# Will this change to a Trainium2 kernel pass its check?

The kernel runs 4 model parts in a row (deberta, vae, musicgen, opt350) on the 8 cores of one Trainium2 chip. It is written with Tile and Bass and kept as a source tree under src/, which a build step joins into one file. The check builds it, runs it in the instruction-level simulator with the race detector on, and compares the outputs with a reference. The source before the change passes.

## The change

~~~diff
--- a/src/musicgen/layer.py
+++ b/src/musicgen/layer.py
@@ -21,17 +21,18 @@
         else:
             nc.vector.tensor_scalar_mul(t[:], ps, scale)
         return t
+    def prepare(self):
+        nc = self.env.nc
+        self.weights.cols.turn()
+        self.mask, self.pick = self.buf("mask"), self.buf("pick")
+        causal_mask(self.env, self.mask, MASKED)
+        nc.gpsimd.memset(self.pick[:], 0.0)
+        nc.gpsimd.affine_select(out=self.pick[:], in_=self.pick[:], pattern=[[-1, NEXT]], compare_op=ALU.not_equal, fill=0.125, base=NEXT - T, channel_multiplier=1)
     def source(self):
-        env, nc = self.env, self.env.nc
-        self.weights.cols.turn()
+        env = self.env
         memt = transposed(env, self.buf("memT"), self.weights.mem, DM)
         self.ckt = self._copy("ckT", columns_product(env, self.w["ck"], memt, KM, T))
         self.cv = self._copy("cv", rows_product(env, self.w["cv"], memt, KM, T))
-        self.mask = self.buf("mask")
-        causal_mask(env, self.mask, MASKED)
-        self.pick = self.buf("pick")
-        nc.gpsimd.memset(self.pick[:], 0.0)
-        nc.gpsimd.affine_select(out=self.pick[:], in_=self.pick[:], pattern=[[-1, NEXT]], compare_op=ALU.not_equal, fill=0.125, base=NEXT - T, channel_multiplier=1)
     def take(self, odd_rows):
         mine, self.got = self.buf("mine"), self.buf("got")
         x = Spread(self.env, self.got[:], 64)
@@ -50,14 +51,16 @@
             normalize(self.env, halves[0], mean, rs, t[:, HALVES[0]])
         gained_transpose(self.env, t, T, KD // times, cols[f"g_{norm}"], cols[f"b_{norm}"], ht, times)
         return ht
-    def _add_output(self, weight, mt, x, name, warm):
+    def _add_output(self, weight, mt, x, name, meanwhile):
         env, nc = self.env, self.env.nc
         self.x.gather(self.all[:], mt[:])
         self.x.close()
         banks = [env.banks("a") for _ in HALVES]
         for ps, half in zip(banks, x):
             nc.tensor.matmul(ps[:], lhsT=env.consts.ident[:], rhs=half, start=True, stop=False)
-        env.consts.warm(env, warm)
+        env.tc.no_sync_barrier()
+        meanwhile()
+        env.tc.no_sync_barrier()
         y, stats = self.buf(name), RowStats(env, T, 2)
         for h, (ps, at) in enumerate(zip(banks, HALVES)):
             for r in range(KD):
@@ -66,7 +69,7 @@
         for ps, at in zip(banks, HALVES):
             nc.scalar.copy(out=y[:, at], in_=ps[:])
         return y, stats, [ps[:] for ps in banks]
-    def self_attention(self, warm):
+    def self_attention(self, meanwhile):
         env = self.env
         self._open()
         stats = RowStats(env, T, 1)
@@ -76,15 +79,15 @@
         kt = self._copy("kT", columns_product(env, self.w["k"], ht, KD, T), act=True)
         v = self._copy("v", rows_product(env, self.w["v"], ht, KD, T), act=True)
         mt = two_heads(env, self.buf, qt, kt, v, self.mask)
-        self.y, self.stats, self.ps = self._add_output("o", mt, (self.got[:], self.got[:]), "x1", warm)
-    def cross_attention(self, warm):
+        self.y, self.stats, self.ps = self._add_output("o", mt, (self.got[:], self.got[:]), "x1", meanwhile)
+    def cross_attention(self, meanwhile):
         env = self.env
         self._open()
         ht = self._transposed(self.stats, self.ps, "c")
         qt = self._copy("qT", columns_product(env, self.w["cq"], ht, KD, T), -SCALE)
         mt = two_heads(env, self.buf, qt, self.ckt, self.cv)
         env.nc.scalar.preload_act_table(ACT.Gelu_apprx_tanh)
-        self.y, self.stats, self.ps = self._add_output("co", mt, [self.y[:, at] for at in HALVES], "x2", warm)
+        self.y, self.stats, self.ps = self._add_output("co", mt, [self.y[:, at] for at in HALVES], "x2", meanwhile)
     def mlp(self):
         env, nc = self.env, self.env.nc
         self.parts24, part = self.buf("parts24"), self.buf("part24")
--- a/src/musicgen/plan.py
+++ b/src/musicgen/plan.py
@@ -3,7 +3,7 @@
 from src.musicgen.config import D, DM, KD, KF, KM, OWN_D, OWN_FF, T
 BUFFERS = [
     Buf("m_vec", (128,), BF, "v1", "m1"),
-    Buf("m_vecT", (48,), F32, "m1", "m3"),
+    Buf("m_vecT", (48,), F32, "v3", "m3"),
     Buf("m_mem", (DM,), BF, "v1", "m1"),
     Buf("m_memT", (KM, T), BF, "m1", "m1"),
     *(Buf(f"m_w_{n}", (KM, OWN_D), BF, "v1", "m1") for n in ("ck", "cv")),
@@ -15,7 +15,7 @@
     Buf("m_w_co", (KD, D), BF, "d_mlp", "m2"),
     Buf("m_w_up", (KD, OWN_FF), BF, "v3", "m3"),
     Buf("m_w_down", (KF, D), BF, "v3", "o2"),
-    Buf("m_mask", (T,), BF, "m1", "m1"),
+    Buf("m_mask", (T,), BF, "v3", "m1"),
     Buf("m_mine", (512,), BF, "v3", "m1"),
     Buf("m_got", (512,), BF, "v3", "m1"),
     Buf("m_x1", (D,), BF, "m1", "m2"),
@@ -27,11 +27,11 @@
     *(Buf(f"m_{n}", (2, T), BF, "m1", "m2") for n in ("pb", "pT")),
     Buf("m_all", (8, T), BF, "m1", "m2", 2),
     Buf("m_hid", (KF, T), BF, "m3", "o2"),
-    Buf("m_pick", (24,), BF, "m1", "m3"),
+    Buf("m_pick", (24,), BF, "v3", "m3"),
     Buf("m_part24", (KD * 24,), BF, "m3", "m3"),
     Buf("m_parts24", (8, KD * 24), BF, "m2", "o1"),
-    Buf("m_part", (D,), BF, "o1", "o2"),
-    Buf("m_parts", (8, OWN_D), BF, "o1", "o2"),
+    Buf("m_part", (D,), BF, "m3", "o2"),
+    Buf("m_parts", (8, OWN_D), BF, "m3", "o2"),
     Buf("m_own", (OWN_D,), BF, "o1", "o2"),
     Buf("m_y", (D,), BF, "o1", "o2"),
 ]
--- a/src/opt350/layer.py
+++ b/src/opt350/layer.py
@@ -56,7 +56,7 @@
         x.gather(got[:], mt[:])
         x.close()
         ps, self.x1 = self._start(self.xt, 0), self.buf("x1")
-        fill()
+        self.env.consts.warm(env, 3)
         self._norm(self._tiles("o", got, KD, KD, ps), "a", self.x1)
     def mlp(self, fill):
         env, nc = self.env, self.env.nc
--- a/src/schedule.py
+++ b/src/schedule.py
@@ -79,23 +79,30 @@
     y0_main = d.collect(d.main)
     v.attention(rest.step)
     m.take(v.odd_rows)
+    m.prepare()
     rest.drain()
     v.all_rows()
     y0_main.store()
-    m.source()
     hold(m.got[:])
     o.weights.output()
-    m.self_attention(9)
+    def first_wait():
+        m.source()
+        env.consts.warm(env, 4)
+    def second_wait():
+        o.keys()
+        env.consts.warm(env, 3)
+    m.self_attention(first_wait)
     y0_rest = d.collect(d.rest)
     hold(m.all[:])
     o.weights.mlp()
-    m.cross_attention(9)
+    m.cross_attention(second_wait)
     y0_rest.store()
     y1_all = v.collect()
     m.mlp()
-    o.keys()
+    rest.add(m.output())
+    rest.step(1)
     y1_all.store()
-    rest.add(m.output())
     o.attention(m.parts24, rest.step)
     o.mlp(rest.step)
+    rest.drain()
 
~~~

## Review

The diff moves m.source, o.keys and the start of the m.output work, and widens several lifetimes in src/musicgen/plan.py. In which order do the phases run in src/schedule.py, and what is rest?

~~~text
$ cat -n src/schedule.py | sed -n '1,80p'
1	from concourse.bass import MemoryType
2	from src.common.arena import Arena, Banks
3	from src.common.consts import Consts, buffers
4	from src.common.stream import Stream
5	from src.common.weave import Filler
6	from src.deberta import layer as deberta
7	from src.deberta.config import MAIN0, T
8	from src.deberta.plan import BUFFERS as DEBERTA
9	from src.musicgen import layer as musicgen
10	from src.musicgen.plan import BUFFERS as MUSICGEN
11	from src.opt350 import layer as opt350
12	from src.opt350.plan import BUFFERS as OPT350
13	from src.stages import STAGES
14	from src.vae import layer as vae
15	from src.vae.config import HALO, KC, OWN
16	from src.vae.plan import BUFFERS as VAE
17	SMALL_SLOTS = 4
18	ARENA_BYTES = 188 * 1024
19	ROLES = {
20	    "t": (0, 1, 2),
21	    "o": (2, 1, 1),
22	    "sb": (3, 1, 1),
23	    "sa": (4, 2, 2),
24	    "a": (2, 1, 2),
25	    "g": (2, 1, 1),
26	    "r": (3, 1, 1),
27	    "m": (4, 1, 4),
28	    "w": (4, 1, 4),
29	}
30	def run_all(env):
31	    tc = env.tc
32	    with (
33	        tc.tile_pool(name="small", bufs=SMALL_SLOTS) as small,
34	        tc.tile_pool(name="arena", bufs=1) as arena,
35	        tc.tile_pool(name="banks", bufs=1, space=MemoryType.PSUM) as banks,
36	        tc.manual_schedule(),
37	    ):
38	        env.small_pool = small
39	        env.arena = Arena(env, arena, [*buffers(STAGES[0], STAGES[-1]), *DEBERTA, *VAE, *MUSICGEN, *OPT350], STAGES, ARENA_BYTES)
40	        env.banks = Banks(banks, ROLES)
41	        stages(env)
42	def stages(env):
43	    d, v, m, o = deberta.Layer(env), vae.Layer(env), musicgen.Layer(env), opt350.Layer(env)
44	    env.stream = Stream(env)
45	    d.load_first()
46	    env.consts = Consts(env)
47	    env.consts.warm(env, 8)
48	    hold = env.stream.hold
49	    d.project()
50	    d.attend()
51	    hold(d.mix_main[:])
52	    v.w.convs()
53	    v.w.projections()
54	    m.weights.outputs()
55	    d.main.attention_output(d.mix_main, d.own_main)
56	    v.prepare()
57	    d.main.up()
58	    rest = Filler(env.tc)
59	    rest.add(d.rest.attention_output(d.mix_rest, d.own_rest))
60	    d.main.down(rest.step)
61	    rest.drain()
62	    v.w.turn()
63	    v.share_first(d.main.t, d.cols["g_m"], d.cols["b_m"])
64	    rest.add(d.rest.mlp())
65	    d.main.result(v.xh[:, :, HALO : HALO + OWN], KC)
66	    rest.step(2)
67	    hold(v.got[:8])
68	    m.weights.source()
69	    v.first(rest.step)
70	    rest.step(2)
71	    hold(v.got[:8])
72	    m.weights.projections()
73	    v.second(rest.step)
74	    rest.add(v.w.turn_keys(), first=True)
75	    rest.step(5)
76	    hold(v.all[:])
77	    m.weights.mlp()
78	    o.weights.early()
79	    y0_main = d.collect(d.main)
80	    v.attention(rest.step)
~~~

schedule.py lines 42 to 80 gave the phase order up to v.attention, the diff shows m.take after it, and rest is one Filler whose work may be stepped or drained. The diff edits Buf lifetimes and what runs while _add_output holds its banks, and line 2 names src/common/arena.py. How are bytes and PSUM banks placed there?

~~~text
$ cat -n src/common/arena.py | sed -n '1,80p'
1	from concourse import mybir
2	from src.common.env import F32
3	ALIGN = 32
4	class Buf:
5	    def __init__(self, name, cols, dtype, first, last, bufs=1):
6	        self.name, self.cols, self.dtype, self.bufs = name, tuple(cols), dtype, bufs
7	        self.first, self.last = first, last
8	        n = mybir.dt.size(dtype)
9	        for c in self.cols:
10	            n *= c
11	        self.slot = -(-n // ALIGN) * ALIGN
12	        self.size = self.slot * bufs
13	def place(bufs, stages, limit):
14	    at = {s: i for i, s in enumerate(stages)}
15	    span = {b.name: (at[b.first], at[b.last]) for b in bufs}
16	    assert len(span) == len(bufs), "two buffers share a name"
17	    order = sorted(bufs, key=lambda b: (-(b.size * (1 + span[b.name][1] - span[b.name][0])), -b.size, b.name))
18	    placed, offsets = [], {}
19	    for b in order:
20	        lo, hi = span[b.name]
21	        busy = sorted((o, o + n) for o, n, l, h in placed if l <= hi and lo <= h)
22	        offset = 0
23	        for a, z in busy:
24	            if a - offset >= b.size:
25	                break
26	            offset = max(offset, z)
27	        assert offset + b.size <= limit, f"no room for {b.name}: {b.size} bytes from {offset}, limit {limit}"
28	        placed.append((offset, b.size, lo, hi))
29	        offsets[b.name] = offset
30	    return offsets
31	def peaks(bufs, stages):
32	    at = {s: i for i, s in enumerate(stages)}
33	    return {s: sum(b.size for b in bufs if at[b.first] <= i <= at[b.last]) for i, s in enumerate(stages)}
34	class Arena:
35	    def __init__(self, env, pool, bufs, stages, limit):
36	        self.pool, self.env = pool, env
37	        self.bufs = {b.name: b for b in bufs}
38	        self.offsets = place(bufs, stages, limit)
39	        self.top = max(self.offsets[b.name] + b.size for b in bufs)
40	    def __call__(self, name):
41	        b = self.bufs[name]
42	        return self.pool.tile([128, *b.cols], b.dtype, name=name, offset=self.offsets[name], bufs=b.bufs)
43	class Banks:
44	    BANK = 2048
45	    def __init__(self, pool, roles):
46	        self.pool, self.roles = pool, roles
47	    def __call__(self, role, dtype=F32, cols=None):
48	        first, width, slots = self.roles[role]
49	        cols = cols or width * self.BANK // mybir.dt.size(dtype)
50	        return self.pool.tile([128, cols], dtype, name=f"ps_{role}", tag=f"ps_{role}", offset=first * self.BANK, bufs=slots)
~~~

schedule.py lines 5 and 58 showed rest as Filler(env.tc) from src/common/weave.py, and left open what step and drain do. The diff moves the add of m.output ahead of y1_all.store and steps it once there. Does step with a count run whole pieces, and what does drain do?

~~~text
$ cat -n src/common/weave.py | sed -n '1,60p'
1	PE, ANY = "pe", "any"
2	class Filler:
3	    def __init__(self, tc):
4	        self.tc, self.queue, self.kind = tc, [], None
5	    def add(self, pieces, first=False):
6	        self.queue.insert(0 if first else len(self.queue), [pieces, next(pieces)])
7	    def step(self, n=1, kind=ANY):
8	        self.tc.no_sync_barrier()
9	        while n > 0 and self.queue and (kind == ANY or self.queue[0][1] == PE):
10	            n -= 1
11	            self.queue[0][1] = next(self.queue[0][0], None)
12	            if self.queue[0][1] is None:
13	                self.queue.pop(0)
14	        self.tc.no_sync_barrier()
15	    def drain(self):
16	        self.step(1 << 30)
~~~

schedule.py lines 42 to 80 did not show the bodies of the musicgen phases. The diff changes src/musicgen/layer.py around source, prepare, _add_output and the two attention phases. Which tiles, banks and engines do the phases up to self_attention use in the old source?

~~~text
$ cat -n src/musicgen/layer.py | sed -n '1,80p'
1	from src.common.env import ACT, ALU
2	from src.common.exchange import Exchange, Spread
3	from src.common.heads import causal_mask, two_heads
4	from src.common.norms import RowStats, gained_transpose, normalize, normalize_halves
5	from src.common.products import columns_product, rows_product, sum_parts, transposed
6	from src.common.weave import ANY
7	from src.musicgen.config import D, DM, EPS, KD, KF, KM, MASKED, OWN_D, SCALE, T
8	from src.musicgen.weights import Weights
9	NEXT = 24
10	HALVES = (slice(0, 512), slice(512, 1024))
11	class Layer:
12	    def __init__(self, env):
13	        self.env, self.weights = env, Weights(env)
14	        self.w, self.buf = self.weights.w, lambda n: env.arena(f"m_{n}")
15	    def _copy(self, name, ps, scale=None, act=False):
16	        t, nc = self.buf(name), self.env.nc
17	        if act:
18	            nc.scalar.activation(out=t[:], in_=ps, func=ACT.Copy, scale=scale or 1.0)
19	        elif scale is None:
20	            nc.vector.tensor_copy(out=t[:], in_=ps)
21	        else:
22	            nc.vector.tensor_scalar_mul(t[:], ps, scale)
23	        return t
24	    def source(self):
25	        env, nc = self.env, self.env.nc
26	        self.weights.cols.turn()
27	        memt = transposed(env, self.buf("memT"), self.weights.mem, DM)
28	        self.ckt = self._copy("ckT", columns_product(env, self.w["ck"], memt, KM, T))
29	        self.cv = self._copy("cv", rows_product(env, self.w["cv"], memt, KM, T))
30	        self.mask = self.buf("mask")
31	        causal_mask(env, self.mask, MASKED)
32	        self.pick = self.buf("pick")
33	        nc.gpsimd.memset(self.pick[:], 0.0)
34	        nc.gpsimd.affine_select(out=self.pick[:], in_=self.pick[:], pattern=[[-1, NEXT]], compare_op=ALU.not_equal, fill=0.125, base=NEXT - T, channel_multiplier=1)
35	    def take(self, odd_rows):
36	        mine, self.got = self.buf("mine"), self.buf("got")
37	        x = Spread(self.env, self.got[:], 64)
38	        odd_rows(mine[:64, :])
39	        x.send(mine[:64, :])
40	    def _open(self):
41	        self.all = self.buf("all")
42	        self.x = Exchange(self.env, [self.all[:]])
43	    def _transposed(self, stats, halves, norm, times=1):
44	        mean, rs = stats.finish(EPS)
45	        self.env.consts.warm(self.env, 4)
46	        t, ht, cols = self.buf("t"), self.buf("hT"), self.weights.cols
47	        if times == 1:
48	            normalize_halves(self.env, halves, mean, rs, [t[:, at] for at in HALVES])
49	        else:
50	            normalize(self.env, halves[0], mean, rs, t[:, HALVES[0]])
51	        gained_transpose(self.env, t, T, KD // times, cols[f"g_{norm}"], cols[f"b_{norm}"], ht, times)
52	        return ht
53	    def _add_output(self, weight, mt, x, name, warm):
54	        env, nc = self.env, self.env.nc
55	        self.x.gather(self.all[:], mt[:])
56	        self.x.close()
57	        banks = [env.banks("a") for _ in HALVES]
58	        for ps, half in zip(banks, x):
59	            nc.tensor.matmul(ps[:], lhsT=env.consts.ident[:], rhs=half, start=True, stop=False)
60	        env.consts.warm(env, warm)
61	        y, stats = self.buf(name), RowStats(env, T, 2)
62	        for h, (ps, at) in enumerate(zip(banks, HALVES)):
63	            for r in range(KD):
64	                nc.tensor.matmul(ps[:], lhsT=self.all[:, r, :], rhs=self.w[weight][:, r, at], start=False, stop=r == KD - 1)
65	            stats.add(h, ps[:])
66	        for ps, at in zip(banks, HALVES):
67	            nc.scalar.copy(out=y[:, at], in_=ps[:])
68	        return y, stats, [ps[:] for ps in banks]
69	    def self_attention(self, warm):
70	        env = self.env
71	        self._open()
72	        stats = RowStats(env, T, 1)
73	        stats.add(0, self.got[:])
74	        ht = self._transposed(stats, [self.got[:]], "a", 2)
75	        qt = self._copy("qT", columns_product(env, self.w["q"], ht, KD, T), -SCALE)
76	        kt = self._copy("kT", columns_product(env, self.w["k"], ht, KD, T), act=True)
77	        v = self._copy("v", rows_product(env, self.w["v"], ht, KD, T), act=True)
78	        mt = two_heads(env, self.buf, qt, kt, v, self.mask)
79	        self.y, self.stats, self.ps = self._add_output("o", mt, (self.got[:], self.got[:]), "x1", warm)
80	    def cross_attention(self, warm):
~~~

arena.py showed bytes shared only between disjoint stage ranges, and schedule.py role "a" on banks 2 and 3, and roles "o", "g", "r" and "sb" also starting there. Hazards: work placed in _add_output may need banks 2 or 3 while both are held; moved tiles may overlap others; an exchange count may be met by another sender. Which code asks for which role?

~~~text
$ grep -rnE 'banks\(|banks,|env\.banks|^def |semaphore|no_sync_barrier|STAGES' src/common
src/common/products.py:2:def transposed(env, out, x, cols, rows=128):
src/common/products.py:4:    ps = env.banks("t", BF, n * rows)
src/common/products.py:9:def columns_product(env, w, ht, steps, n, cols=slice(0, 128), ps=None):
src/common/products.py:10:    ps = ps if ps is not None else env.banks("m")[:, :n]
src/common/products.py:14:def rows_product(env, w, ht, steps, n, cols=slice(0, 128), ps=None):
src/common/products.py:15:    ps = ps if ps is not None else env.banks("m")[:n, : cols.stop - cols.start]
src/common/products.py:19:def sum_parts(env, parts, cols):
src/common/products.py:20:    ps = env.banks("m")[:, :cols]
src/common/arena.py:13:def place(bufs, stages, limit):
src/common/arena.py:31:def peaks(bufs, stages):
src/common/stream.py:6:        self.sems = [env.tc.alloc_semaphore(f"load_{i}") for i in range(RING)]
src/common/stream.py:19:def rows_first(env, name, ap, queue=None):
src/common/stream.py:42:        ps = env.banks("t", BF, 128)
src/common/counters.py:3:        self.sem, self.n, self.seen = tc.alloc_semaphore(name), 0, {}
src/common/counters.py:12:def done(counters, tiles, early=()):
src/common/routes.py:14:def arms(tc):
src/common/weave.py:8:        self.tc.no_sync_barrier()
src/common/weave.py:14:        self.tc.no_sync_barrier()
src/common/consts.py:9:def rank_table():
src/common/consts.py:21:def make_flip(nc, t):
src/common/consts.py:45:        ps = env.banks("w")
src/common/consts.py:50:def buffers(first, last):
src/common/env.py:8:def whole(t):
src/common/heads.py:3:def causal_mask(env, t, value):
src/common/heads.py:7:def two_heads(env, buf, qt, kt, v, mask=None):
src/common/heads.py:12:        lo, ps = slice(E * h, E * (h + 1)), env.banks("m")
src/common/heads.py:24:    tp = env.banks("t", BF, 256)
src/common/heads.py:28:    o = env.banks("m")
src/common/norms.py:2:def rsqrt(env, v, cols, out=None):
src/common/norms.py:19:def normalize(env, x, mean, rs, out):
src/common/norms.py:21:def normalize_halves(env, halves, mean, rs, outs):
src/common/norms.py:27:def gained_transpose(env, t, rows, tiles, gain, bias, out, times=1):
src/common/norms.py:30:    parts = [(env.banks("t", BF, n * rows), lo, n) for lo, n in ((0, cut), (cut, tiles - cut))]
src/common/norms.py:52:        ps = env.banks("m")[:, :n]
src/common/norms.py:63:        ps = env.banks("m")[:n, 0:1]
src/common/norms.py:73:        ps = env.banks("m")[:, :n]
~~~

The weave file showed that step advances generator pieces between two no_sync_barriers and that drain does so until empty; layer.py showed that _add_output holds two "a" banks over the moved work. The diff puts o.keys there. Which tiles does o.keys use, and where does o.attention open its exchange?

~~~text
$ cat -n src/opt350/layer.py | sed -n '1,80p'
1	from src.common.env import ALU, BF
2	from src.common.exchange import Exchange
3	from src.common.norms import ColumnNorm
4	from src.common.products import columns_product, sum_parts
5	from src.opt350.attention import attend, constants, transpose_keys
6	from src.opt350.config import B, D, E, EPS, KD, KF, SCALE
7	from src.opt350.weights import Weights
8	def spread(v, tiles):
9	    return v.unsqueeze(2).to_broadcast([128, tiles, B])
10	class Layer:
11	    def __init__(self, env):
12	        self.env, self.weights = env, Weights(env)
13	        self.w, self.buf = self.weights.w, lambda n: env.arena(f"o_{n}")
14	    def keys(self):
15	        self.v = self.weights.v
16	        self.v.turn()
17	        self.kt = transpose_keys(self.env, self.weights.kp)
18	        self.tables = constants(self.env)
19	        self.qb = self.buf("qb")
20	        self.env.nc.gpsimd.memset(self.qb[:], 0.0)
21	    def _new_token(self, name, w, bias):
22	        t = self.buf(name)
23	        ps = columns_product(self.env, self.w[w], self.xt, KD, B)
24	        self.env.nc.vector.tensor_scalar(out=t[:], in0=ps, scalar1=self.v[bias], scalar2=None, op0=ALU.add)
25	        return t
26	    def _queries(self):
27	        ps = columns_product(self.env, self.w["q"], self.xt, KD, B)
28	        for h in range(2):
29	            at = slice(E * h, E * (h + 1))
30	            self.env.nc.vector.tensor_scalar(out=self.qb[at, :, h], in0=ps[at, :], scalar1=self.v["b_q"][at, :], scalar2=-SCALE, op0=ALU.add, op1=ALU.mult)
31	    def _start(self, x, row):
32	        nc, ps = self.env.nc, self.env.banks("a")
33	        for n in range(KD):
34	            at = ps[:, B * n : B * (n + 1)]
35	            nc.tensor.matmul(at, lhsT=self.weights.rows[0:1, row, 128 * n : 128 * (n + 1)], rhs=self.env.consts.row[0:1, :B], start=n == 0, stop=False)
36	            nc.tensor.matmul(at, lhsT=self.env.consts.ident[:], rhs=x[:, n, :], start=False, stop=False)
37	        return ps
38	    def _tiles(self, w, x, steps, tiles, ps=None):
39	        first, ps = ps is None, self.env.banks("a") if ps is None else ps
40	        for n in range(tiles):
41	            for k in range(steps):
42	                start, stop = first and n == k == 0, (n, k) == (tiles - 1, steps - 1)
43	                self.env.nc.tensor.matmul(ps[:, B * n : B * (n + 1)], lhsT=self.w[w][:, k, 128 * n : 128 * (n + 1)], rhs=x[:, k, :], start=start, stop=stop)
44	        return ps[:, : tiles * B].rearrange("p (k b) -> p k b", k=tiles)
45	    def _norm(self, z, norm, out):
46	        n = ColumnNorm(self.env, z, KD, B, EPS, self.buf("c"), self.buf("w"))
47	        n.run(self.v[f"g_{norm}"], self.v[f"b_{norm}"], out[:])
48	    def attention(self, parts, fill):
49	        env, nc = self.env, self.env.nc
50	        self.xt, got = self.buf("xT"), self.buf("all")
51	        x = Exchange(env, [got[:]])
52	        nc.vector.tensor_copy(out=self.xt[:].rearrange("p k b -> p (k b)"), in_=sum_parts(env, parts, KD * B))
53	        self._queries()
54	        kn, vn = self._new_token("kn", "k", "b_k"), self._new_token("vn", "v", "b_v")
55	        mt = attend(env, self.tables, self.qb, kn, vn, self.kt, self.weights.vp)
56	        x.gather(got[:], mt[:])
57	        x.close()
58	        ps, self.x1 = self._start(self.xt, 0), self.buf("x1")
59	        fill()
60	        self._norm(self._tiles("o", got, KD, KD, ps), "a", self.x1)
61	    def mlp(self, fill):
62	        env, nc = self.env, self.env.nc
63	        up, hid, part, parts = self.buf("u"), self.buf("hid"), self.buf("part"), self.buf("parts")
64	        x = Exchange(env, [parts[:]])
65	        nc.vector.tensor_add(out=up[:], in0=self._tiles("up", self.x1, KD, KF), in1=spread(self.v["b_up"], KF))
66	        nc.vector.tensor_scalar_max(hid[:], up[:], 0.0)
67	        nc.vector.tensor_copy(out=part[:].rearrange("p (k b) -> p k b", k=KD), in_=self._tiles("down", hid, KF, KD))
68	        x.gather(parts[:], part[:])
69	        x.close()
70	        ps = self._start(self.x1, 1)
71	        fill()
72	        for r in range(8):
73	            nc.tensor.matmul(ps[:, : KD * B], lhsT=env.consts.ident[:], rhs=parts[:, r, :], start=False, stop=r == 7)
74	        yt, y = self.buf("yT"), self.buf("y")
75	        self._norm(ps[:, : KD * B].rearrange("p (k b) -> p k b", k=KD), "m", yt)
76	        fill()
77	        ps = env.banks("t", BF, D)
78	        for k in range(KD):
79	            nc.tensor.transpose(ps[:B, 128 * k : 128 * (k + 1)], yt[:, k, :], env.consts.ident[:])
80	        nc.vector.tensor_copy(out=y[:B, :], in_=ps[:B, :])
~~~

Those musicgen lines showed phases up to self_attention. The diff steps the first piece of m.output before o.attention and widens m_part and m_parts to m3. Which pieces does output yield, and which tiles and exchange does each piece use?

~~~text
$ cat -n src/musicgen/layer.py | sed -n '80,140p'
80	    def cross_attention(self, warm):
81	        env = self.env
82	        self._open()
83	        ht = self._transposed(self.stats, self.ps, "c")
84	        qt = self._copy("qT", columns_product(env, self.w["cq"], ht, KD, T), -SCALE)
85	        mt = two_heads(env, self.buf, qt, self.ckt, self.cv)
86	        env.nc.scalar.preload_act_table(ACT.Gelu_apprx_tanh)
87	        self.y, self.stats, self.ps = self._add_output("co", mt, [self.y[:, at] for at in HALVES], "x2", warm)
88	    def mlp(self):
89	        env, nc = self.env, self.env.nc
90	        self.parts24, part = self.buf("parts24"), self.buf("part24")
91	        x = Exchange(env, [self.parts24[:]])
92	        ht = self._transposed(self.stats, self.ps, "m")
93	        self.hid, sums = self.buf("hid"), env.banks("g")
94	        for n in range(KD):
95	            nc.tensor.matmul(sums[:, NEXT * n : NEXT * (n + 1)], lhsT=self.y[:, 128 * n : 128 * (n + 1)], rhs=self.pick[:], start=n == 0, stop=False)
96	        for f0 in (0, 2):
97	            ps = env.banks("m")
98	            for f in (f0, f0 + 1):
99	                columns_product(env, self.w["up"], ht, KD, T, slice(128 * f, 128 * (f + 1)), ps[:, T * (f - f0) : T * (f - f0 + 1)])
100	            nc.scalar.activation(out=self.hid[:, f0 : f0 + 2, :].rearrange("p f t -> p (f t)"), in_=ps[:, : 2 * T], func=ACT.Gelu_apprx_tanh)
101	        nc.scalar.preload_act_table(ACT.Exp)
102	        for n in range(KD):
103	            for f in range(KF):
104	                nc.tensor.matmul(sums[:, NEXT * n : NEXT * (n + 1)], lhsT=self.w["down"][:, f, 128 * n : 128 * (n + 1)], rhs=self.hid[:, f, T - NEXT : T], start=False, stop=n == KD - 1 and f == KF - 1)
105	        nc.vector.tensor_copy(out=part[:], in_=sums[:, : KD * NEXT])
106	        x.gather(self.parts24[:], part[:])
107	        x.close()
108	    def output(self):
109	        env, nc = self.env, self.env.nc
110	        yield ANY
111	        part, parts = self.buf("part"), self.buf("parts")
112	        x = Exchange(env, [parts[:]], stream="y2")
113	        for at in HALVES:
114	            ps = rows_product(env, self.w["down"], self.hid, KF, T, at)
115	            nc.vector.scalar_tensor_tensor(out=part[:, at], in0=self.y[:, at], scalar=0.125, in1=ps, op0=ALU.mult, op1=ALU.add)
116	        x.scatter(parts[:], part[:])
117	        x.close()
118	        yield ANY
119	        out = self.buf("y")
120	        full = out[:].rearrange("p (r c) -> p r c", r=8)
121	        x = Exchange(env, [full], stream="y2")
122	        own = self._copy("own", sum_parts(env, parts, OWN_D))
123	        x.gather(full, own[:])
124	        x.close()
125	        yield ANY
126	        nc.sync.dma_start(out=env.outs[2], in_=out[:])
~~~

The arena lines left open which other buffers share bytes with the musicgen ones; the diff changes m_vecT, m_mask, m_pick, m_part and m_parts. What are the full lifetimes in src/musicgen/plan.py, including m_memT and the weights?

~~~text
$ cat -n src/musicgen/plan.py | sed -n '1,40p'
1	from src.common.arena import Buf
2	from src.common.env import BF, F32
3	from src.musicgen.config import D, DM, KD, KF, KM, OWN_D, OWN_FF, T
4	BUFFERS = [
5	    Buf("m_vec", (128,), BF, "v1", "m1"),
6	    Buf("m_vecT", (48,), F32, "m1", "m3"),
7	    Buf("m_mem", (DM,), BF, "v1", "m1"),
8	    Buf("m_memT", (KM, T), BF, "m1", "m1"),
9	    *(Buf(f"m_w_{n}", (KM, OWN_D), BF, "v1", "m1") for n in ("ck", "cv")),
10	    Buf("m_ckT", (T,), BF, "m1", "m2"),
11	    Buf("m_cv", (OWN_D,), BF, "m1", "m2"),
12	    *(Buf(f"m_w_{n}", (KD, OWN_D), BF, "v2", "m1") for n in "qkv"),
13	    Buf("m_w_cq", (KD, OWN_D), BF, "v2", "m2"),
14	    Buf("m_w_o", (KD, D), BF, "d_mlp", "m1"),
15	    Buf("m_w_co", (KD, D), BF, "d_mlp", "m2"),
16	    Buf("m_w_up", (KD, OWN_FF), BF, "v3", "m3"),
17	    Buf("m_w_down", (KF, D), BF, "v3", "o2"),
18	    Buf("m_mask", (T,), BF, "m1", "m1"),
19	    Buf("m_mine", (512,), BF, "v3", "m1"),
20	    Buf("m_got", (512,), BF, "v3", "m1"),
21	    Buf("m_x1", (D,), BF, "m1", "m2"),
22	    Buf("m_x2", (D,), BF, "m2", "o2"),
23	    Buf("m_t", (D,), BF, "m1", "m3"),
24	    Buf("m_hT", (KD, T), BF, "m1", "m3"),
25	    *(Buf(f"m_{n}", (T,), BF, "m1", "m2") for n in ("qT", "kT", "v", "mixT")),
26	    Buf("m_p", (2, T), F32, "m1", "m2"),
27	    *(Buf(f"m_{n}", (2, T), BF, "m1", "m2") for n in ("pb", "pT")),
28	    Buf("m_all", (8, T), BF, "m1", "m2", 2),
29	    Buf("m_hid", (KF, T), BF, "m3", "o2"),
30	    Buf("m_pick", (24,), BF, "m1", "m3"),
31	    Buf("m_part24", (KD * 24,), BF, "m3", "m3"),
32	    Buf("m_parts24", (8, KD * 24), BF, "m2", "o1"),
33	    Buf("m_part", (D,), BF, "o1", "o2"),
34	    Buf("m_parts", (8, OWN_D), BF, "o1", "o2"),
35	    Buf("m_own", (OWN_D,), BF, "o1", "o2"),
36	    Buf("m_y", (D,), BF, "o1", "o2"),
37	]
~~~

The grep and layer lines showed source products on role "m" (banks 4 to 7) and transposes on "t" (0 and 1), away from "a"; output is unchanged but now starts before o.attention. Still open: bytes of tiles that o.keys now makes in m2, and bytes of rest work drained after m.prepare. Which stages do the other plans give these buffers?

~~~text
$ grep -rnE 'Buf\(f?"[^m].*"(v2|v3|m1|m2|m3|o1)"|STAGES *=|^ +"v3"|= *\(?\[?"d_' src
src/opt350/plan.py:6:    Buf("o_vec", (128,), BF, "v3", "m3"),
src/opt350/plan.py:7:    Buf("o_vecT", (56,), F32, "m2", "o2"),
src/opt350/plan.py:8:    *(Buf(f"o_w_{n}", (KD, 128), BF, "v3", "o1") for n in "qkv"),
src/opt350/plan.py:9:    Buf("o_kp", (B, 2 * E), BF, "v3", "m3"),
src/opt350/plan.py:10:    Buf("o_vp", (B, 2 * E), BF, "v3", "o1"),
src/opt350/plan.py:11:    Buf("o_kT", (B, S), BF, "m2", "o1"),
src/opt350/plan.py:12:    Buf("o_w_o", (KD, D), BF, "m1", "o1"),
src/opt350/plan.py:13:    Buf("o_w_up", (KD, OWN_FF), BF, "m2", "o2"),
src/opt350/plan.py:14:    Buf("o_w_down", (KF, D), BF, "m2", "o2"),
src/opt350/plan.py:15:    Buf("o_unfold", (B,), F32, "m2", "o1"),
src/opt350/plan.py:16:    Buf("o_ramp", (B,), F32, "m2", "o1"),
src/opt350/plan.py:17:    Buf("o_heads", (2, E), F32, "m2", "o1"),
src/opt350/plan.py:18:    Buf("o_xT", (KD, B), BF, "o1", "o1"),
src/opt350/plan.py:19:    *(Buf(f"o_{n}", (B,), F32, "o1", "o1") for n in ("kn", "vn", "new")),
src/opt350/plan.py:20:    Buf("o_qb", (B, 2), BF, "m2", "o1"),
src/opt350/plan.py:21:    Buf("o_rows", (2, D), BF, "m2", "o2"),
src/opt350/plan.py:22:    Buf("o_sT", (BH,), F32, "o1", "o1"),
src/opt350/plan.py:23:    Buf("o_sn", (B, 2), F32, "o1", "o1"),
src/opt350/plan.py:24:    *(Buf(f"o_{n}", (S + 1,), F32, "o1", "o1") for n in ("p", "pn")),
src/opt350/plan.py:25:    Buf("o_pT", (BH,), BF, "o1", "o1"),
src/opt350/plan.py:26:    Buf("o_last", (128,), F32, "o1", "o1"),
src/opt350/plan.py:27:    Buf("o_mixT", (B,), BF, "o1", "o1"),
src/opt350/plan.py:28:    Buf("o_all", (8, B), BF, "m3", "o1"),
src/opt350/plan.py:29:    Buf("o_c", (KD, B), F32, "o1", "o2"),
src/opt350/plan.py:30:    Buf("o_w", (KD, B), BF, "o1", "o2"),
src/opt350/plan.py:31:    Buf("o_x1", (KD, B), BF, "o1", "o2"),
src/opt350/plan.py:35:    Buf("o_parts", (8, KD * B), BF, "o1", "o2"),
src/stages.py:1:STAGES = ("d_in", "d_att", "d_mlp", "v1", "v2", "v3", "m1", "m2", "m3", "o1", "o2")
src/deberta/plan.py:34:    Buf("d_up", (KD, KF * 128), BF, "d_in", "v2"),
src/deberta/plan.py:35:    Buf("d_down", (KF, D), BF, "d_in", "v3"),
src/deberta/plan.py:37:    Buf("d_vec2T", (60,), F32, "d_att", "v3"),
src/deberta/plan.py:42:    Buf("dm_y", (D,), BF, "v1", "v3"),
src/deberta/plan.py:43:    *(Buf(f"dr_{n}", (KD, OWN_REST), t, "d_mlp", "v3") for n, t in (("z", F32), ("c", F32), ("w", BF), ("x1T", BF), ("yT", BF))),
src/deberta/plan.py:44:    Buf("dr_hid", (KF, OWN_REST), BF, "v1", "v3"),
src/deberta/plan.py:45:    Buf("dr_y", (D,), BF, "v2", "m1"),
src/vae/plan.py:6:    Buf("v_vecT", (52,), F32, "d_mlp", "v3"),
src/vae/plan.py:8:    *(Buf(f"v_w_c2_{j}", (KC, C), BF, "d_att", "v2") for j in range(3)),
src/vae/plan.py:9:    Buf("v_w_k", (KC, C), BF, "d_mlp", "v2"),
src/vae/plan.py:10:    *(Buf(f"v_w_{n}", (KC, C), BF, "d_mlp", "v3") for n in "qvo"),
src/vae/plan.py:11:    Buf("v_half", (4 * KC,), F32, "d_mlp", "v3"),
(66 lines in all)
~~~

The grep (cut at 40 of 66) put the keys tiles o_vecT, o_kT, o_unfold, o_ramp, o_heads and o_qb in m2. d_up ends at v2, d_down and the listed dr_ tiles at v3 except dr_y, which lasts to m1, while m.prepare writes before rest.drain. Which rest pieces read d_up?

~~~text
$ cat -n src/deberta/rest.py | sed -n '10,75p'
10	        self.env, self.w, self.cols, self.buf = env, w, cols, lambda n: env.arena(f"dr_{n}")
11	    def _evacuate(self, ps, z, bias):
12	        b = self.cols[bias].unsqueeze(2).to_broadcast([128, KD, N])
13	        self.env.nc.vector.tensor_add(out=z[:], in0=ps[:, : KD * N].rearrange("p (k t) -> p k t", k=KD), in1=b)
14	    def _norm(self, z, which, out):
15	        norm = ColumnNorm(self.env, z, KD, N, EPS, self.buf("c"), self.buf("w"))
16	        norm.cast()
17	        yield ANY
18	        norm.center()
19	        yield ANY
20	        norm.root(self.cols[f"g_{which}"])
21	        yield ANY
22	        norm.scale(self.cols[f"b_{which}"], out[:])
23	    def _product(self, ps, j, terms):
24	        for i, (lhs, rhs) in enumerate(terms):
25	            self.env.nc.tensor.matmul(ps[:, N * j : N * (j + 1)], lhsT=lhs, rhs=rhs, start=i == 0, stop=i == len(terms) - 1)
26	    def attention_output(self, mix, x):
27	        w, ident, ps = self.w["wo"], self.env.consts.ident, self.env.banks("m")
28	        for j in range(KD):
29	            if j % 2 == 0:
30	                yield PE
31	            self._product(ps, j, [(x[:N, at(j)], ident[:N, :N]), *((w[:, r, at(j)], mix[:, r, :]) for r in range(8))])
32	        yield ANY
33	        z, self.x1 = self.buf("z"), self.buf("x1T")
34	        self._evacuate(ps, z, "b_o")
35	        yield from self._norm(z, "a", self.x1)
36	    def mlp(self):
37	        env, nc, x1, hid = self.env, self.env.nc, self.x1, self.buf("hid")
38	        for f0 in range(0, KF, 4):
39	            yield PE
40	            ps = env.banks("m")
41	            for i in range(4):
42	                for k in range(KD):
43	                    nc.tensor.matmul(ps[:, N * i : N * (i + 1)], lhsT=self.w["up"][:, k, at(f0 + i)], rhs=x1[:, k, :], start=k == 0, stop=k == KD - 1)
44	            for i in range(4):
45	                f = f0 + i
46	                nc.scalar.activation(out=hid[:, f, :], in_=ps[:, N * i : N * (i + 1)], func=ACT.Gelu_apprx_tanh, bias=self.cols["b_up"][:, f : f + 1], scale=1.0)
47	        ps = env.banks("r")
48	        for j in range(KD):
49	            yield PE
50	            self._product(ps, j, [(env.consts.ident[:], x1[:, j, :]), *((self.w["down"][:, k, at(j)], hid[:, k, :]) for k in range(KF))])
51	        yield ANY
52	        z, yt = self.buf("z"), self.buf("yT")
53	        self._evacuate(ps, z, "b_down")
54	        yield from self._norm(z, "m", yt)
55	        yield ANY
56	        ps = env.banks("t", BF, D)
57	        for k in range(KD):
58	            nc.tensor.transpose(ps[:N, at(k)], yt[:, k, :], env.consts.ident[:])
59	        self.y = self.buf("y")
60	        nc.vector.tensor_copy(out=self.y[:N, :], in_=ps[:N, :])
~~~

The grep left the exchange untouched. The diff opens the y2 Exchange of m.output before the one of o.attention, and widens m_parts to m3, so the order of rounds and counts matters. Which semaphores and waits does Exchange use?

~~~text
$ cat -n src/common/exchange.py | sed -n '1,80p'
1	from contextlib import ExitStack
2	from src.common.routes import arms
3	CHIP = [list(range(8))]
4	class Exchange:
5	    def __init__(self, env, outs, sems=1, **how):
6	        self.env, self._stack = env, ExitStack()
7	        self.cc = self._stack.enter_context(env.tc.collective(replica_groups=CHIP, shared_outs=outs, sems=sems, **how))
8	        self.sems = self.cc.sems
9	    def close(self):
10	        self._stack.close()
11	    def _broadcast(self, out, in_, slot, **pattern):
12	        inc = self.cc.remote_dma_broadcast_einops(out, in_, remote_sem=self.sems[slot], **pattern)
13	        self.cc.wait_inc(self.sems[slot], inc, acquire=[out])
14	    def gather(self, out, in_, slot=0):
15	        self._broadcast(out, in_, slot, repeat="R p f -> S p R f")
16	    def scatter(self, out, in_, slot=0):
17	        self._broadcast(out, in_, slot, rearrange="R p (S f) -> S p R f")
18	    def neighbours(self, out, first, last, slot=0):
19	        cc, n, arrived = self.cc, first.shape[0], self.sems[slot]
20	        for arm in arms(self.env.tc):
21	            me, total = arm.rank, 0
22	            for to, at, src in ((me + 1, 0, last), (me - 1, n, first)):
23	                if 0 <= to < 8:
24	                    cc.remote_dma(out[at : at + n, :], src, remote_sem=arrived, **arm.to(to))
25	                    total += arm.increments(to, me)
26	            cc.wait_inc(arrived, total, acquire=[out])
27	class Collect:
28	    def __init__(self, env, name, in_, out, rows):
29	        self.env, self.out, self.rows, self.in_ = env, out, rows, in_
30	        self.landing = env.nc.dram_tensor(name, [7 * rows, in_.shape[1]], in_.dtype)[:, :]
31	        x = Exchange(env, [self.landing], stream="collect", alternate_barrier_sems=True)
32	        cc, arrived = x.cc, x.sems[0]
33	        for arm in arms(env.tc):
34	            if arm.rank:
35	                at = self.landing[rows * (arm.rank - 1) : rows * arm.rank, :]
36	                cc.remote_dma(at, in_, remote_sem=arrived, **arm.to(0))
37	            else:
38	                cc.wait_entry_barrier(synchronizes=[self.landing])
39	                cc.wait_inc(arrived, sum(arm.increments(src, 0) for src in range(1, 8)), acquire=[self.landing])
40	        x.close()
41	    def store(self):
42	        sync = self.env.nc.sync
43	        first = sync.partition_id() < 1
44	        sync.dma_start(out=self.out[0 : self.rows, :], in_=self.in_, cond=first)
45	        sync.dma_start(out=self.out[self.rows : 8 * self.rows, :], in_=self.landing, cond=first)
46	class Spread:
47	    def __init__(self, env, out, rows):
48	        self.env, self.out, self.rows = env, out, rows
49	        self.x = Exchange(env, [out], alternate_barrier_sems=True)
50	    def send(self, in_):
51	        env, out, rows, cc, arrived = self.env, self.out, self.rows, self.x.cc, self.x.sems[0]
52	        senders = out.shape[0] // rows
53	        for arm in arms(env.tc):
54	            me = arm.rank
55	            if me < senders:
56	                at = out[rows * me : rows * (me + 1), :]
57	                for dst in range(8):
58	                    if dst != me:
59	                        cc.remote_dma(at, in_, remote_sem=arrived, **arm.to(dst))
60	                env.nc.gpsimd.dma_start(out=at, in_=in_)
61	            else:
62	                cc.wait_entry_barrier(synchronizes=[out])
63	            cc.wait_inc(arrived, sum(arm.increments(src, me) for src in range(senders) if src != me), acquire=[out])
64	        self.x.close()
~~~

Exchange showed collectives with acquire on arrivals, and output in src/musicgen/layer.py passes the stream name y2; neither shows how waits are queued. rest.py showed d_up read by the first KF/4 pieces; step totals stay open. The other bank hazard is o.keys within cross_attention. Which PSUM roles, tiles and engines do transpose_keys and constants use?

~~~text
$ cat -n src/opt350/attention.py | sed -n '1,70p'
1	from src.common.env import ACT, ALU, AX, BF, F32
2	from src.opt350.config import B, E, S
3	BH = 2 * B
4	def transpose_keys(env, kp):
5	    nc = env.nc
6	    kt = env.arena("o_kT")
7	    for b in range(0, B, 8):
8	        ps = env.banks("t", BF, 8 * S)
9	        for i in range(8):
10	            nc.tensor.transpose(ps[:, S * i : S * (i + 1)], kp[:, b + i, :], env.consts.ident[:])
11	        nc.vector.tensor_copy(out=kt[:, b : b + 8, :], in_=ps[:].rearrange("p (b s) -> p b s", b=8))
12	    return kt
13	def constants(env):
14	    nc = env.nc
15	    unfold, ramp, heads = (env.arena(n)[:BH] for n in ("o_unfold", "o_ramp", "o_heads"))
16	    nc.gpsimd.memset(unfold[:], 1.0)
17	    nc.gpsimd.affine_select(out=unfold[:], in_=unfold[:], pattern=[[-2, B]], compare_op=ALU.is_ge, fill=0.0, base=0, channel_multiplier=1)
18	    nc.gpsimd.affine_select(out=unfold[:], in_=unfold[:], pattern=[[2, B]], compare_op=ALU.is_ge, fill=0.0, base=1, channel_multiplier=-1)
19	    nc.gpsimd.iota(ramp[:], pattern=[[-2, B]], base=0, channel_multiplier=1, allow_small_or_imprecise_dtypes=True)
20	    nc.vector.tensor_mul(out=ramp[:], in0=ramp[:], in1=unfold[:])
21	    odd = env.small((1,), F32, "o_odd")[:BH]
22	    nc.vector.tensor_reduce(out=odd[:], in_=ramp[:], axis=AX.X, op=ALU.add)
23	    nc.vector.tensor_copy(out=heads[:, 1, :], in_=odd[:].to_broadcast([BH, E]))
24	    nc.vector.tensor_scalar(out=heads[:, 0, :], in0=heads[:, 1, :], scalar1=-1.0, scalar2=1.0, op0=ALU.mult, op1=ALU.add)
25	    return unfold, heads
26	def attend(env, tables, qb, kn, vn, kt, vp):
27	    nc, consts, new = env.nc, env.consts, env.arena
28	    unfold, heads = tables
29	    ps = env.banks("m")
30	    for b in range(B):
31	        nc.tensor.matmul(ps[:, 2 * b : 2 * b + 2], lhsT=kt[:, b, :], rhs=qb[:, b, :], start=True, stop=True)
32	    st = new("o_sT")
33	    nc.vector.tensor_copy(out=st[:], in_=ps[:, :BH])
34	    sn = new("o_sn")
35	    nc.vector.tensor_mul(out=sn[:], in0=qb[:], in1=kn[:].unsqueeze(2).to_broadcast([128, B, 2]))
36	    s = env.banks("a")
37	    nc.tensor.transpose(s[:BH, :S], st[:], consts.identf[:])
38	    nc.tensor.matmul(s[:BH, S : S + 1], lhsT=sn[:].rearrange("p b h -> p (b h)"), rhs=consts.one[:], start=True, stop=True)
39	    low = env.small((1,), F32, "o_low")[:BH]
40	    nc.vector.tensor_reduce(out=low[:], in_=s[:BH, : S + 1], axis=AX.X, op=ALU.min)
41	    p = new("o_p")[:BH]
42	    total = env.small((1,), F32, "o_total")[:BH]
43	    nc.scalar.activation(out=p[:], in_=s[:BH, : S + 1], func=ACT.Exp, bias=low[:], scale=-1.0, accum_out=total[:])
44	    inv = env.small((1,), F32, "o_inv")[:BH]
45	    nc.vector.reciprocal(inv[:], total[:])
46	    pn = new("o_pn")[:BH]
47	    nc.vector.tensor_scalar_mul(pn[:], p[:], inv[:])
48	    tp = env.banks("a")
49	    nc.tensor.transpose(tp[:, :BH], pn[:, :S], consts.identf[:BH, :BH])
50	    pt = new("o_pT")
51	    nc.vector.tensor_copy(out=pt[:], in_=tp[:, :BH])
52	    o = env.banks("m")
53	    for b in range(B):
54	        nc.tensor.matmul(o[:, 2 * b : 2 * b + 2], lhsT=vp[:, b, :], rhs=pt[:, 2 * b : 2 * b + 2], start=True, stop=True)
55	    last = new("o_last")[:BH]
56	    nc.vector.tensor_scalar_mul(last[:], heads[:].rearrange("p h e -> p (h e)"), pn[:, S : S + 1])
57	    pl = env.banks("a")
58	    nc.tensor.matmul(pl[:, :B], lhsT=last[:], rhs=unfold[:], start=True, stop=True)
59	    newest = new("o_new")
60	    nc.vector.tensor_mul(out=newest[:], in0=pl[:, :B], in1=vn[:])
61	    mt = new("o_mixT")
62	    for h in range(2):
63	        at = slice(E * h, E * (h + 1))
64	        nc.vector.tensor_add(out=mt[at, :], in0=o[at, h : BH : 2], in1=newest[at, :])
65	    return mt
~~~

attention.py answered: the keys transposes use role "t" with vector copies, and constants runs on gpsimd and vector without a bank, so no "a" bank is requested. Still open: the full byte placement, the rest step total before m.prepare, and the collective's queue order. Does the changed kernel pass, as the closed hazards suggest?

## Verdict

1. The change moves causal mask, pick and cols.turn to v3, source and o.keys inside _add_output, and m.output's first piece ahead of o.attention. 2. Banks: _add_output holds two "a" tiles (banks 2, 3). Source uses "m" (4 to 7) and "t" (0, 1) in products.py; the column turns, now in prepare and o.keys, use "t" in stream.py line 42; transpose_keys uses "t", constants none. No cycle with "a" appears. 3. Bytes: place() in arena.py separates overlapping stages. m_mask, m_pick and m_vecT now begin at v3, m_part and m_parts at m3. The o.keys tiles read in opt350/plan.py begin at m2, and kp lasts to m3. 4. m.prepare now precedes rest.drain. d_down and the dr_ tiles last to v3 or m1, so they stay apart. d_up ends at v2, and the step totals were not read in full, so this stays open but likely harmless. 5. Source fills ckT and cv before cross_attention reads them; mask is ready before two_heads. 6. Filler: add stops at the first yield, step(1) runs the scatter piece, and the two fills in o.mlp run the gather and the store; hid, x2 and w_down last to o2. Both y2 exchanges keep their relative order. The collective's queue order and the total fit in 188 KB were not opened. 7. The greatest remaining risk is placement; it likely fits, and the kernel likely passes.

Forecast: passes.

## The check

~~~text
tile_stack_deberta_vae_musicgen_opt350.py: 38 modules, 1896 lines
Relative error of output 0 in the simulator: 3.900e-03
Relative error of output 1 in the simulator: 4.738e-03
Relative error of output 2 in the simulator: 5.710e-03
Relative error of output 3 in the simulator: 1.147e-02
1 passed
~~~

## What the pass rests on

The check passed with all four relative errors at or below 1.147e-02. The bank choice of transpose_keys should decide whether o.keys can run inside _add_output. Does the kernel still build when line 8 of src/opt350/attention.py asks for role "g", which lies on bank 2?

In cross_attention, _add_output takes both "a" tiles (banks 2 and 3), starts their sums, then runs o.keys between two barriers, and ends the sums only afterwards. transpose_keys takes role "t" on banks 0 and 1, apart from them. With role "g" on bank 2 its first tile needs the bytes of an "a" tile whose last uses stand later in program order, behind the barrier. The transposes then wait for the sums and the sums for the barrier, so Tile's scheduler should find a deadlock of tile slots.

~~~diff
--- a/src/opt350/attention.py
+++ b/src/opt350/attention.py
@@ -5,7 +5,7 @@
     nc = env.nc
     kt = env.arena("o_kT")
     for b in range(0, B, 8):
-        ps = env.banks("t", BF, 8 * S)
+        ps = env.banks("g", BF, 8 * S)
         for i in range(8):
             nc.tensor.transpose(ps[:, S * i : S * (i + 1)], kp[:, b + i, :], env.consts.ident[:])
         nc.vector.tensor_copy(out=kt[:, b : b + 8, :], in_=ps[:].rearrange("p (b s) -> p b s", b=8))
~~~

Likely a deadlock at the build: Tile's scheduler should report that the tile ps_g of transpose_keys waits for a slot or for the release of a ps_a tile held by _add_output. The 8 cores should not run.

~~~text
tile_stack_deberta_vae_musicgen_opt350.py: 38 modules, 1896 lines
E   concourse.bass_interp.DeadlockException: Deadlock detected!
E   Tile ps_g_7549 (needed by I-7550, InstMatmult from src/opt350/attention.py:10) is waiting for a slot of tag 'ps_g' (without tag= or offset=, a tile's tag is its name) of pool 'banks' (bufs=1); live tiles on the bytes of that tag's free slots: ps_a_7540.
E   If tiles on the same bytes must be live at the same time, give one of them other bytes, for example with offset= or a larger ring window.
Core 0 deadlocked waiting for tile slot ps_g_7549 (space=PSUM, bytes=262144, tag=Some("ps_g_banks_101")) in I-7550
(cores stuck: [0]; every core's waits and its program are in check.log)
1 failed
~~~

## Why

In src/musicgen/layer.py, _add_output holds two "a" tiles on PSUM banks 2 and 3 while the moved work runs between two barriers; the remaining sums into them come after it. In cross_attention that work includes o.keys, whose transpose_keys takes role "t" on banks 0 and 1, and the changed kernel passed. With only that role changed to "g", on bank 2, Tile's scheduler refused the build: ps_g_7549, needed at src/opt350/attention.py line 10, waited for a slot while ps_a_7540 was live on its bytes. The runs isolate this bank choice, not the widened lifetimes, the place of m.prepare or the earlier start of m.output. Work between the start and the end of the held "a" sums built where its PSUM tiles lay on other banks, and deadlocked where the key transposes took one of theirs.

Read before the verdict: src/schedule.py:1-80, src/common/arena.py:1-80, src/common/weave.py:1-60, src/musicgen/layer.py:1-80, src/opt350/layer.py:1-80, src/musicgen/layer.py:80-140, src/musicgen/plan.py:1-40, src/deberta/rest.py:10-75, src/common/exchange.py:1-80, src/opt350/attention.py:1-70.
